# Will this change to a Trainium2 kernel pass its check?

The kernel runs 3 model parts in a row (beit, qwen317, starcoder3) on the 8 cores of one Trainium2 chip. It is written with Tile and Bass and kept as a source tree under src/, which a build step joins into one file. The check builds it, runs it in the instruction-level simulator with the race detector on, and compares the outputs with a reference. The source before the change passes.

## The change

~~~diff
--- a/src/beit/mix.py
+++ b/src/beit/mix.py
@@ -1,10 +1,10 @@
 from src.beit.config import DH, HEADS, TILES
-from src.beit.scores import READ
+from src.beit.scores import READ, done
 from src.common import turn
-from src.common.core import ALU
+from src.common.core import ALU, BF
 from src.common.order import after
 def turn_head(k, n, head):
-    k.pe.wait_ge(k.s[f"r{head}"], 2 * (READ + n + 1))
+    k.pe.wait_ge(k.s[f"r{head}"], done(n))
     turn.transposes(k, 2 * n + head, k["p"][:, n % 2, head, :], TILES)
     turn.copy_out(k, 2 * n + head, k["pt"][:, head, :], TILES, act=head == 1)
 def emit(k, n):
@@ -12,16 +12,19 @@
     pe.wait_ge(k.s["r2"], 2 * (READ + n))
     for head in range(HEADS):
         pe.wait_ge(k.s["tb"], 2 * n + head + 1)
+        e = slice(head * DH, head * DH + DH)
         for r in range(TILES):
-            i = pe.matmul(k.ps[2][:, head * 128 : head * 128 + 128], k["v"][:, r, head * 128 : head * 128 + 128], k["pt"][:, head, r * 128 : r * 128 + 128],
-                          start=r == 0, stop=r == TILES - 1, skip_group_check=True)
+            i = pe.matmul(k.ps[2][:, e], k["pt"][:, head, r * 128 : r * 128 + 128], k["v"][:, r, e], start=r == 0, stop=r == TILES - 1, skip_group_check=True)
     i.then_inc(k.s["a.av"], 1)
-    for head in range(HEADS):
-        mine, ones = (slice(0, DH), slice(DH, 128)) if head == 0 else (slice(DH, 128), slice(0, DH))
-        c = slice(head * 128, head * 128 + 128)
-        after(v.reciprocal(out=k["rec"][mine, 0:128], in_=k.ps[2][ones, c]), k.s["a.av"], n + 1).then_inc(dv, 1)
-    for head in range(HEADS):
-        mine = slice(0, DH) if head == 0 else slice(DH, 128)
-        i = v.tensor_tensor(out=k["mixT"][mine, n % 2, :], in0=k.ps[2][mine, head * 128 : head * 128 + 128], in1=k["rec"][mine, 0:128], op=ALU.mult)
-        after(i, dv, 4 * n + head + 1).then_inc(dv, 1)
+    v.wait_ge(k.s["r0"], done(n))
+    after(v.reciprocal(out=k["rcp"][:, n % 2, :], in_=k["psum"][:, n % 2, :]), k.s["r1"], done(n)).then_inc(dv, 1)
+    v.wait_ge(k.s["a.av"], n + 1)
+    wide = k["rcp"][:, n % 2, :].unsqueeze(2).to_broadcast([128, HEADS, DH])
+    out, ps = (t.rearrange("p (h d) -> p h d", h=HEADS) for t in (k["mixn"][:, n % 2, :], k.ps[2][:, 0:128]))
+    after(v.tensor_tensor(out=out, in0=ps, in1=wide, op=ALU.mult), dv, 2 * n + 1).then_inc(dv, 1)
+def flip(k, n):
+    k.pe.wait_ge(k.s["a.dv"], 2 * n + 2)
+    out = k.ps[2][:].bitcast(BF)[:, 512:640]
+    k.pe.transpose(out, k["mixn"][:, n % 2, :], k["ident"][:]).then_inc(k.s["a.t1"], 1)
+    after(k.act.copy(out=k["mixT"][:, n % 2, :], in_=out), k.s["a.t1"], n + 1).then_inc(k.s["a.me"], 1)
 
--- a/src/beit/oproj.py
+++ b/src/beit/oproj.py
@@ -4,7 +4,7 @@
 def emit(k, n):
     if n == 0:
         stream.need(k, W_O)
-    k.pe.wait_ge(k.s["a.dv"], 4 * n + 4)
+    k.pe.wait_ge(k.s["a.me"], n + 1)
     for h in range(2):
         i = k.pe.matmul(k.ps[2][:, h * 512 : h * 512 + 512], k["mixT"][:, n % 2, :], k["b_wo"][:, h * 512 : h * 512 + 512], start=True, stop=True)
     i.then_inc(k.s["a.op"], 1)
--- a/src/beit/plan.py
+++ b/src/beit/plan.py
@@ -4,14 +4,14 @@
 WEIGHTS = [("b_wqkv", (128, KT, 384), BF), ("b_wo", (128, 1024), BF), ("b_wup", (128, KT, HID), BF), ("b_wdn", (128, KH, 1024), BF)]
 OWNED = [("xo", (128, TILES, 128), BF), ("xb", (128, TILES, 128), F32), ("y0", (128, TILES, 128), BF), ("bl", (128, 128), F32), ("bm", (128, 128), F32)]
 ATTEND = [
-    ("x80", (OWN, 1024), BF), ("xn", (OWN, 1024), BF), ("hs0", (128, KT, OWN), BF), ("hc", (128, KT, T), BF), ("v", (128, TILES, 256), BF),
+    ("x80", (OWN, 1024), BF), ("xn", (OWN, 1024), BF), ("hs0", (128, KT, OWN), BF), ("hc", (128, KT, T), BF), ("v", (128, TILES, 128), BF),
     ("qT", (128, T), BF), ("kT", (128, T), BF), ("pb", (128, HEADS, 1152), BF), ("pt", (128, HEADS, T), BF),
-    ("rec", (128, 128), F32), ("mixT", (128, 2, 128), BF), ("nmax", (128, 2, HEADS), F32),
+    ("psum", (128, 2, HEADS), F32), ("rcp", (128, 2, HEADS), F32), ("mixn", (128, 2, 128), BF), ("mixT", (128, 2, 128), BF), ("nmax", (128, 2, HEADS), F32),
     ("st80", (OWN, 12), F32), ("mv80", (OWN, 2), F32), ("ve80", (OWN, 1), F32), ("rs80", (OWN, 1), F32),
 ]
 FFN = [("fc", (128, 2, KT, 128), BF), ("hid", (128, 2, HID), BF), ("hidT", (128, 2, KH, 128), BF)]
 ARRIVE = [("hr", (128, 2, 8, KT // 2 * OWN), BF)]
-SEMS = ("c.x", "c.xo", "c.pb", "l.dve", "l.pool", "l.pe", "l.act", "q.pe", "q.dve", "q.act", "a.sc", "a.mx", "a.av", "a.dv", "a.op", "o.pl")
+SEMS = ("c.x", "c.xo", "c.pb", "l.dve", "l.pool", "l.pe", "l.act", "q.pe", "q.dve", "q.act", "a.sc", "a.mx", "a.av", "a.dv", "a.t1", "a.me", "a.op", "o.pl")
 FAR = ("x.h0", "x.h1") + tuple(f"x.s{n}" for n in range(TILES)) + tuple(f"x.g{n}" for n in range(TILES)) + ("x.y0",)
 def place(k):
     arena.place(k, WEIGHTS, arena.WA, arena.WB)
--- a/src/beit/qkv.py
+++ b/src/beit/qkv.py
@@ -36,9 +36,7 @@
                           start=False, stop=kt == KT - 1, skip_group_check=True)
         if t >= 3:
             i.then_inc(k.s["q.pe"], 1)
-    dst = k["v"][:].rearrange("p i (a d) -> p i a d", d=64)[:, :, 0:4:3, :]
-    src = k.ps[2][:, 0:640].rearrange("p (i a d) -> p i a d", a=2, d=64)
-    k.act.wait_ge(k.s["c.dve"], 12)
-    after(k.act.copy(out=dst[:, 0:4], in_=src[:, 0:4]), k.s["q.pe"], 3).then_inc(k.s["r2"], 1)
-    after(k.dve.tensor_copy(out=dst[:, 4], in_=src[:, 4]), k.s["q.pe"], 4).then_inc(k.s["r2"], 1)
+    dst, src = k["v"][:].rearrange("p i e -> p (i e)"), k.ps[2]
+    after(k.act.copy(out=dst[:, 0:512], in_=src[:, 0:512]), k.s["q.pe"], 3).then_inc(k.s["r2"], 1)
+    after(k.dve.tensor_copy(out=dst[:, 512:640], in_=src[:, 512:640]), k.s["q.pe"], 4).then_inc(k.s["r2"], 1)
 
--- a/src/beit/scores.py
+++ b/src/beit/scores.py
@@ -1,8 +1,8 @@
-from src.beit.config import DH, HEADS, ORDER, T
+from src.beit.config import DH, ORDER, T
 from src.common.core import ACTF, ALU, AX
 from src.common.order import after
 READ = 2
-def emit(k, n, head):
+def matmul(k, n, head):
     pe, ps, i = k.pe, k.ps[head], ORDER[n]
     e = slice(head * DH, head * DH + DH)
     pe.wait_ge(k.s[f"r{head}"], 2 * (READ + n))
@@ -16,8 +16,11 @@
         pe.matmul(ps[:, a:b], k["qT"][e, i * 128 : i * 128 + 128], k["kT"][e, a:b], start=True, stop=False)
         last = pe.matmul(ps[:, a:b], k["anti"][:], k["pb"][:, head, at + a : at + b], start=False, stop=True)
     last.then_inc(k.s["a.sc"], 1)
+def soft(k, n, head):
     s, m = 2 * n + head, k["nmax"][:, n % 2, head : head + 1]
-    after(k.dve.tensor_reduce(out=m, in_=ps[:, 0:T], axis=AX.X, op=ALU.max, negate=True), k.s["a.sc"], s + 1).then_inc(k.s["a.mx"], 1)
-    i = k.act.activation(out=k["p"][:, n % 2, head, :], in_=ps[:, 0:T], func=ACTF.Exp, bias=m, scale=1.0)
+    after(k.dve.tensor_reduce(out=m, in_=k.ps[head][:, 0:T], axis=AX.X, op=ALU.max, negate=True), k.s["a.sc"], s + 1).then_inc(k.s["a.mx"], 1)
+    i = k.act.activation(out=k["p"][:, n % 2, head, :], in_=k.ps[head][:, 0:T], func=ACTF.Exp, bias=m, scale=1.0, accum_out=k["psum"][:, n % 2, head : head + 1])
     after(i, k.s["a.mx"], s + 1).then_inc(k.s[f"r{head}"], 2)
+def done(n):
+    return 2 * (READ + n + 1)
 
--- a/src/common/consts.py
+++ b/src/common/consts.py
@@ -2,16 +2,15 @@
 from src.common.order import after
 MASKED = -(2.0**100)
 SEMS = ("c.dve", "c.pool")
-DVE_ALL, POOL_ALL = 15, 4
 TABLE = [
     ("ident", (128, 128), BF), ("anti", (128, 128), BF), ("mask", (128, 128), BF), ("same", (128, 16), F32), ("mean8", (128, 128), F32),
-    ("spread", (8, 128), BF), ("ones", (1, 512), BF), ("ones32", (1, 128), F32), ("eps6", (1, 3), F32), ("eps5", (1, 3), F32), ("mhalf", (128, 4), F32), ("ones128", (128, 128), BF),
+    ("spread", (8, 128), BF), ("ones", (1, 512), BF), ("ones32", (1, 128), F32), ("eps6", (1, 3), F32), ("eps5", (1, 3), F32), ("mhalf", (128, 4), F32),
 ]
 def emit(k):
     v, g, dv, pl = k.dve, k.pool, k.s["c.dve"], k.s["c.pool"]
     fills = [(k["ident"][:], 0.0), (k["anti"][:], 0.0), (k["mask"][:], 0.0), (k["spread"][:], 0.0), (k["ones"][:], 1.0), (k["ones32"][:], 1.0),
              (k["mhalf"][:], -0.5), (k["eps6"][:], 0.0), (k["eps6"][:, 1:2], 1e-6), (k["eps5"][:], 0.0), (k["eps5"][:, 1:2], 1e-5),
-             (k["v"][:, :, 64:192], 1.0), (k["ones128"][:], 1.0)]
+             ]
     for n, (ap, value) in enumerate(fills):
         i = v.memset(ap, value)
         (after(i, dv, n) if n in (8, 10) else i).then_inc(dv, 1)
@@ -22,5 +21,5 @@
         after(g.affine_select(out=t, in_=t, compare_op=op, fill=fill, base=base, pattern=pattern, channel_multiplier=1), dv, n + 1).then_inc(pl, 1)
     after(v.tensor_reduce(out=k["same"][:], in_=k["ident"][:].rearrange("p (c t) -> p t c", t=16), axis=AX.X, op=ALU.add), pl, 1).then_inc(dv, 1)
     wide = k["same"][:].unsqueeze(1).to_broadcast([128, 8, 16])
-    after(v.tensor_scalar(out=k["mean8"][:].rearrange("p (c t) -> p c t", t=16), in0=wide, scalar1=0.125, scalar2=None, op0=ALU.mult), dv, 14).then_inc(dv, 1)
+    after(v.tensor_scalar(out=k["mean8"][:].rearrange("p (c t) -> p c t", t=16), in0=wide, scalar1=0.125, scalar2=None, op0=ALU.mult), dv, 12).then_inc(dv, 1)
 
--- a/src/qwen317/mix.py
+++ b/src/qwen317/mix.py
@@ -2,10 +2,16 @@
 from src.common.core import ALU
 from src.common.order import after
 from src.qwen317.config import HEADS
-def emit(k, j, gs, v, g):
+def divide(k, j, gs):
+    v, pn, n = k.dve, k.s["n.pn"], 128 * (j + 1)
+    sem, value = groups.free(gs)
+    after(v.reciprocal(out=k["qrc"][:, j, :], in_=k["qsum"][:, j, :]), k.s[sem], value + 2).then_inc(pn, 1)
+    for h in range(HEADS):
+        i = v.tensor_scalar(out=k["qp"][:, j, h, 0:n], in0=k["qp"][:, j, h, 0:n], scalar1=k["qrc"][:, j, h : h + 1], scalar2=None, op0=ALU.mult)
+        after(i, pn, 3 * j + 1).then_inc(pn, 1)
+def emit(k, j, v, g):
     pe, n = k.pe, j + 1
-    sem, value = groups.free(gs)
-    pe.wait_ge(k.s[sem], value + 2)
+    pe.wait_ge(k.s["n.pn"], 3 * j + 3)
     pe.wait_ge(k.s["tb"], v)
     out = k.ps[3][:].bitcast(k["qp"].dtype)[:, 0 : n * 256]
     for r in range(n):
@@ -17,12 +23,9 @@
     groups.begin(k, g)
     pe.wait_ge(k.s["tb"], v + 1)
     ps = groups.pair(k, g)
-    for at, lhs in ((0, lambda r: k["qv"][:, r, :]), (512, lambda r: k["ones128"][:])):
-        for r in range(n):
-            i = pe.matmul(ps[:, at : at + 256], lhs(r), k["qpt"][:, r * 256 : r * 256 + 256], start=r == 0, stop=r == n - 1)
+    for r in range(n):
+        i = pe.matmul(ps[:, 0:256], k["qraw"][:, r, 384:512], k["qpt"][:, r * 256 : r * 256 + 256], start=r == 0, stop=r == n - 1)
     i.then_inc(k.s["mm"], 1)
-    sem, value = groups.free(g)
-    after(k.dve.reciprocal(out=k["qrec"][:], in_=ps[:, 512:768]), k.s["mm"], g + 1).then_inc(k.s[sem], 1)
-    i = k.dve.tensor_tensor(out=k["qmixT"][:, j, :], in0=ps[:, 0:256], in1=k["qrec"][:], op=ALU.mult)
-    after(i, k.s[sem], value + 1).then_inc(k.s[sem], 1)
+    sem, _ = groups.free(g)
+    after(k.dve.tensor_copy(out=k["qmixT"][:, j, :], in_=ps[:, 0:256]), k.s["mm"], g + 1).then_inc(k.s[sem], 2)
 
--- a/src/qwen317/plan.py
+++ b/src/qwen317/plan.py
@@ -1,15 +1,15 @@
 from src.common import arena
 from src.common.core import BF, F32
 from src.qwen317.config import CHUNKS, HALF, HEADS, HID, KH, KT
-TABLES = [("cos", (128, CHUNKS, 64), BF), ("sin", (128, CHUNKS, 64), BF), ("rot1", (128, CHUNKS, 2, 128), F32), ("rot2", (128, CHUNKS, 2, 128), F32)]
+TABLES = [("cos", (128, CHUNKS, 64), BF), ("sin", (128, CHUNKS, 64), BF), ("rot1", (128, CHUNKS, 384), BF), ("rot2", (128, CHUNKS, 384), BF)]
 OWNED = [("qx2", (128, CHUNKS, 256), F32), ("y1", (128, CHUNKS, 256), BF)]
 ATTEND = [
-    ("qraw", (128, 512), F32), ("qa", (128, 384), F32), ("qb", (128, 384), F32), ("qrow", (128, 384), BF), ("qkT", (128, CHUNKS, 3, 128), BF),
-    ("qv", (128, CHUNKS, 128), BF), ("qpt", (128, 512), BF), ("qmixT", (128, 2, 256), BF),
-    ("qsq", (128, 128), BF), ("qss", (128, CHUNKS, 4), F32), ("qrs", (128, CHUNKS, 4), F32), ("qsc", (128, CHUNKS, 2), F32), ("qnm", (128, CHUNKS, 2), F32), ("qbi", (128, CHUNKS, 2), F32),
+    ("qraw", (128, CHUNKS, 512), BF), ("qa", (128, CHUNKS, 384), BF), ("qb", (128, CHUNKS, 384), BF), ("qrow", (128, CHUNKS, 384), BF), ("qkT", (128, CHUNKS, 3, 128), BF),
+    ("qpt", (128, 512), BF), ("qmixT", (128, 2, 256), BF),
+    ("qsq", (128, 3, 128), BF), ("qsum", (128, CHUNKS, 2), F32), ("qrc", (128, CHUNKS, 2), F32), ("qss", (128, CHUNKS, 4), F32), ("qrs", (128, CHUNKS, 4), F32), ("qsc", (128, CHUNKS, 2), F32), ("qnm", (128, CHUNKS, 2), F32), ("qbi", (128, CHUNKS, 2), F32),
 ]
 FFN = [("qc0", (128, KT, 128), BF), ("qc1", (128, KT, 128), BF), ("qhid", (128, 2, HALF), BF), ("qhidT", (128, 2, KH, 128), BF)]
-SEMS = ("n.cs", "n.rot", "n.act", "n.dv", "n.pl", "n.ex", "n.hid")
+SEMS = ("n.cs", "n.rot", "n.act", "n.dv", "n.pl", "n.ex", "n.pn")
 FAR = ("x.q0", "x.q1", "x.qs0", "x.qs1", "x.qf0", "x.qf1", "x.y1")
 def place(k):
     arena.place(k, ATTEND, arena.WC, arena.WD)
@@ -18,7 +18,6 @@
     arena.place(k, [("q_wdn", (128, KH, 2048), BF)], arena.WA, arena.WB)
     at = arena.place(k, FFN, arena.LIVE + 8 * arena.KIB, arena.END)
     arena.place(k, [("qsil", (128, 2, HALF), F32)], at, arena.END)
-    arena.place(k, [("qrec", (128, 256), F32)], at, arena.END)
     arena.place(k, [("qp", (128, CHUNKS, HEADS, 256), BF)], arena.RSX + 14 * arena.KIB, arena.PART)
     arena.place(k, [(f"qr{j}", (128, 8, 256), BF) for j in range(CHUNKS)], arena.AGX + 10 * arena.KIB, arena.RSX)
     for j, at in ((0, 0), (1, 10)):
--- a/src/qwen317/qkv.py
+++ b/src/qwen317/qkv.py
@@ -3,7 +3,7 @@
 from src.common.order import after
 from src.qwen317.config import DH, EPS, KT, SCALE
 from src.qwen317.plan import W_QKV
-DV, PL = 6, 7
+DV = 7
 def matmul(k, j, g, w):
     unfold.emit(k, k[f"qc{j}"][:], k[f"qr{j}"][:], KT, f"x.q{j}", 16)
     groups.begin(k, g)
@@ -15,46 +15,29 @@
 def rotate(k, j, g):
     v, p, dv, pl, act = k.dve, k.pool, k.s["n.dv"], k.s["n.pl"], k.s["n.act"]
     sem, value = groups.free(g)
-    d0, p0, a0 = DV * j, PL * j, 3 * j
-    if j:
-        k.act.wait_ge(pl, p0)
-        k.act.wait_ge(dv, d0)
-    after(k.act.copy(out=k["qraw"][:], in_=groups.pair(k, g)[:, 0:512]), k.s["mm"], g + 1).then_inc(k.s[sem], 2)
+    d0, a0, ps = DV * j, 4 * j, groups.pair(k, g)
+    raw, qa, qb = k["qraw"][:, j, :], k["qa"][:, j, :], k["qb"][:, j, :]
+    after(k.act.copy(out=raw, in_=ps[:, 0:512]), k.s["mm"], g + 1).then_inc(act, 1)
     for h in range(3):
-        i = k.act.activation(out=k["qsq"][:], in_=k["qraw"][:, h * DH : h * DH + DH], func=ACTF.Square, accum_out=k["qss"][:, j, h : h + 1])
-        after(i, k.s[sem], value + 2) if h == 0 else after(i, act, a0 + h)
-        i.then_inc(act, 1)
-    raw = k["qraw"][:, 0:384].rearrange("p (h s d) -> p h s d", h=3, s=2)
-    qa, qb = (k[t][:].rearrange("p (h s d) -> p h s d", h=3, s=2) for t in ("qa", "qb"))
-    r1, r2 = (k[r][:, j].rearrange("p q (s d) -> p q s d", s=2) for r in ("rot1", "rot2"))
+        i = k.act.activation(out=k["qsq"][:, h, :], in_=ps[:, h * DH : h * DH + DH], func=ACTF.Square, accum_out=k["qss"][:, j, h : h + 1])
+        (after(i, act, a0 + 1) if h == 0 else i).then_inc(*((k.s[sem], 2) if h == 2 else (act, 1)))
     if j == 0:
-        v.wait_ge(k.s["n.rot"], 10)
-    two = [128, 2, 64]
-    wide = k["rot1"][:, j, 0, :].unsqueeze(1).to_broadcast([128, 2, 128])
-    flat = lambda t: k[t][:, 0:256].rearrange("p (h d) -> p h d", h=2)
-    after(v.tensor_tensor(out=flat("qa"), in0=flat("qraw"), in1=wide, op=ALU.mult), k.s[sem], value + 2).then_inc(dv, 1)
+        v.wait_ge(k.s["n.rot"], 18)
+    halves = lambda t: t.rearrange("p (h s d) -> p h s d", h=3, s=2)
+    r2 = k["rot2"][:, j, :].rearrange("p (h s d) -> p h s d", h=3, s=2)
+    after(v.tensor_tensor(out=qa, in0=raw[:, 0:384], in1=k["rot1"][:, j, :], op=ALU.mult), act, a0 + 1).then_inc(dv, 1)
     for s in range(2):
-        v.tensor_tensor(out=qb[:, 0:2, s, :], in0=raw[:, 0:2, 1 - s, :], in1=r2[:, 0, s, :].unsqueeze(1).to_broadcast(two), op=ALU.mult).then_inc(dv, 1)
-    if j:
-        v.wait_ge(k.s["tp"], TURN_ROWS[0] + 1)
-    after(v.tensor_tensor(out=k["qrow"][:, 0:256], in0=k["qa"][:, 0:256], in1=k["qb"][:, 0:256], op=ALU.add), dv, d0 + 3).then_inc(dv, 1)
-    p.wait_ge(k.s[sem], value + 2)
-    p.tensor_tensor(out=k["qa"][:, 256:384], in0=k["qraw"][:, 256:384], in1=k["rot1"][:, j, 1, :], op=ALU.mult).then_inc(pl, 1)
-    for s in range(2):
-        p.tensor_tensor(out=qb[:, 2, s, :], in0=raw[:, 2, 1 - s, :], in1=r2[:, 1, s, :], op=ALU.mult).then_inc(pl, 1)
-    after(p.tensor_tensor(out=k["qa"][:, 256:384], in0=k["qa"][:, 256:384], in1=k["qb"][:, 256:384], op=ALU.add), pl, p0 + 3).then_inc(pl, 1)
-    p.tensor_copy(out=k["qv"][:, j, :], in_=k["qraw"][:, 384:512]).then_inc(pl, 1)
+        v.tensor_tensor(out=halves(qb)[:, :, s, :], in0=halves(raw[:, 0:384])[:, :, 1 - s, :], in1=r2[:, :, s, :], op=ALU.mult).then_inc(dv, 1)
     i = v.tensor_scalar(out=k["qss"][:, j, 0:3], in0=k["qss"][:, j, 0:3], scalar1=1.0 / DH, scalar2=EPS, op0=ALU.mult, op1=ALU.add)
-    after(i, act, a0 + 3).then_inc(dv, 1)
-    after(p.tensor_tensor(out=k["qrs"][:, j, 0:3], in0=k["qss"][:, j, 0:3], in1=k["mhalf"][:, 0:3], op=ALU.pow), dv, d0 + 5).then_inc(pl, 1)
-    if j:
-        p.wait_ge(k.s["tp"], TURN_ROWS[0] + 1)
-    i = p.tensor_scalar(out=k["qrow"][:, 256:384], in0=k["qa"][:, 256:384], scalar1=k["qrs"][:, j, 2:3], scalar2=None, op0=ALU.mult)
-    after(i, pl, p0 + 6).then_inc(pl, 1)
-    after(v.tensor_scalar(out=k["qsc"][:, j, :], in0=k["qrs"][:, j, 0:2], scalar1=SCALE, scalar2=None, op0=ALU.mult), pl, p0 + 6).then_inc(dv, 1)
+    after(i, k.s[sem], value + 2).then_inc(dv, 1)
+    after(p.tensor_tensor(out=k["qrs"][:, j, 0:3], in0=k["qss"][:, j, 0:3], in1=k["mhalf"][:, 0:3], op=ALU.pow), dv, d0 + 4).then_inc(pl, 1)
+    after(v.tensor_tensor(out=k["qrow"][:, j, :], in0=qa, in1=qb, op=ALU.add), dv, d0 + 3).then_inc(dv, 1)
+    v.wait_ge(pl, j + 1)
+    row = k["qrow"][:, j, 256:384]
+    after(v.tensor_scalar(out=row, in0=row, scalar1=k["qrs"][:, j, 2:3], scalar2=None, op0=ALU.mult), dv, d0 + 5).then_inc(dv, 1)
+    v.tensor_scalar(out=k["qsc"][:, j, :], in0=k["qrs"][:, j, 0:2], scalar1=SCALE, scalar2=None, op0=ALU.mult).then_inc(dv, 1)
 def turn_rows(k, j, v):
-    k.pe.wait_ge(k.s["n.dv"], DV * j + 4)
-    k.pe.wait_ge(k.s["n.pl"], PL * j + 7)
-    turn.emit(k, v, k["qkT"][:, j].rearrange("p h t -> p (h t)"), k["qrow"][:], 3)
+    k.pe.wait_ge(k.s["n.dv"], DV * j + 6)
+    turn.emit(k, v, k["qkT"][:, j].rearrange("p h t -> p (h t)"), k["qrow"][:, j, :], 3)
 TURN_ROWS = (15, 16)
 
--- a/src/qwen317/scores.py
+++ b/src/qwen317/scores.py
@@ -17,6 +17,7 @@
     after(k.dve.tensor_tensor(out=k["qbi"][:, j, :], in0=k["qnm"][:, j, :], in1=k["qsc"][:, j, :], op=ALU.mult), k.s["n.ex"], 2 * j + 1).then_inc(k.s["n.ex"], 1)
     sem, _ = groups.free(g)
     for h in range(HEADS):
-        i = k.act.activation(out=k["qp"][:, j, h, 0:n], in_=ps[:, h * 256 : h * 256 + n], func=ACTF.Exp, bias=k["qbi"][:, j, h : h + 1], scale=k["qsc"][:, j, h : h + 1])
+        i = k.act.activation(out=k["qp"][:, j, h, 0:n], in_=ps[:, h * 256 : h * 256 + n], func=ACTF.Exp, bias=k["qbi"][:, j, h : h + 1], scale=k["qsc"][:, j, h : h + 1],
+                             accum_out=k["qsum"][:, j, h : h + 1])
         after(i, k.s["n.ex"], 2 * j + 2).then_inc(k.s[sem], 1)
 
--- a/src/qwen317/tables.py
+++ b/src/qwen317/tables.py
@@ -7,13 +7,15 @@
     g, rot = k.pool, k.s["n.rot"]
     g.wait_ge(k.s["n.cs"], 32)
     g.wait_ge(k.s["c.act"], 1)
-    gain = k["gqk"][:].rearrange("p (q s d) -> p q s d", q=2, s=2)
     for j in range(CHUNKS):
-        r1, r2 = (k[r][:, j].rearrange("p q (s d) -> p q s d", s=2) for r in ("rot1", "rot2"))
-        cos, sin = (k[c][:, j, :].unsqueeze(1).to_broadcast([128, 2, 64]) for c in ("cos", "sin"))
-        for s in range(2):
-            g.tensor_tensor(out=r1[:, :, s, :], in0=gain[:, :, s, :], in1=cos, op=ALU.mult).then_inc(rot, 1)
-            g.tensor_tensor(out=r2[:, :, s, :], in0=gain[:, :, 1 - s, :], in1=sin, op=ALU.mult).then_inc(rot, 1)
-        g.wait_ge(rot, 5 * j + 4)
+        r1, r2 = (k[r][:, j, :].rearrange("p (h s d) -> p h s d", h=3, s=2) for r in ("rot1", "rot2"))
+        for heads, at in (((0, 2), 0), ((2, 3), 128)):
+            n = heads[1] - heads[0]
+            cos, sin = (k[c][:, j, :].unsqueeze(1).to_broadcast([128, n, 64]) for c in ("cos", "sin"))
+            for s in range(2):
+                gain = lambda half: k["gqk"][:, at + half * 64 : at + half * 64 + 64].unsqueeze(1).to_broadcast([128, n, 64])
+                g.tensor_tensor(out=r1[:, slice(*heads), s, :], in0=gain(s), in1=cos, op=ALU.mult).then_inc(rot, 1)
+                g.tensor_tensor(out=r2[:, slice(*heads), s, :], in0=gain(1 - s), in1=sin, op=ALU.mult).then_inc(rot, 1)
+        g.wait_ge(rot, 9 * j + 8)
         g.tensor_scalar(out=r2[:, :, 0, :], in0=r2[:, :, 0, :], scalar1=-1.0, scalar2=None, op0=ALU.mult).then_inc(rot, 1)
 
--- a/src/schedule.py
+++ b/src/schedule.py
@@ -34,16 +34,27 @@
     for name, count in arrived + sent:
         k.pool.wait_ge(k.s[name], 16 * count)
 def beit_layer(k):
-    scores.emit(k, 0, 0)
-    scores.emit(k, 0, 1)
+    for head in range(2):
+        scores.matmul(k, 0, head)
+        scores.soft(k, 0, head)
     k.pe.wait_ge(k.s["c.act"], 1)
     for n in range(5):
-        for head in range(2):
-            if n < 4:
-                scores.emit(k, n + 1, head)
-            mix.turn_head(k, n, head)
+        if n < 4:
+            scores.matmul(k, n + 1, 0)
+        if n:
+            mix.flip(k, n - 1)
+        if n < 4:
+            scores.soft(k, n + 1, 0)
+        mix.turn_head(k, n, 0)
+        if n:
+            oproj.emit(k, n - 1)
+        mix.turn_head(k, n, 1)
+        if n < 4:
+            scores.matmul(k, n + 1, 1)
+            scores.soft(k, n + 1, 1)
         mix.emit(k, n)
-        oproj.emit(k, n)
+    mix.flip(k, 4)
+    oproj.emit(k, 4)
     for n in range(5):
         unit_mid(k, n, n, 1 + n // 2)
     up.emit(k, 0, 0)
@@ -81,10 +92,12 @@
         q_qkv.turn_rows(k, j, q_qkv.TURN_ROWS[j])
     q_scores.emit(k, 0, 12, q_qkv.TURN_ROWS[0])
     q_scores.emit(k, 1, 13, q_qkv.TURN_ROWS[1])
-    q_mix.emit(k, 0, 12, 17, 14)
+    q_mix.divide(k, 0, 12)
+    q_mix.emit(k, 0, 17, 14)
     q_oproj.emit(k, 0, 0, 14, 15, 10)
     q_oproj.emit(k, 0, 1, 14, 16, 11)
-    q_mix.emit(k, 1, 13, 18, 17)
+    q_mix.divide(k, 1, 13)
+    q_mix.emit(k, 1, 18, 17)
     q_oproj.emit(k, 1, 0, 17, 18, 12)
     q_oproj.emit(k, 1, 1, 17, 19, 13)
     for j, (u, sends) in enumerate(((10, 5), (11, 4))):
~~~

## Review

The change rewrites the attention tail of two layers, moves semaphore counts and alters tile sizes, but nothing of src/ outside the diff has been printed. In which order does the unchanged schedule emit the beit and qwen317 parts, and what comes before and after them?

~~~text
$ cat -n src/schedule.py | sed -n '1,80p'
1	from src import setup
2	from src.beit import ln_in, mid, mix, oproj, out, plan as beit, qkv, scores, down, up
3	from src.common import arena, stream, vectors
4	from src.qwen317 import down as q_down, gate_up, ln_in as q_in, mid as q_mid, mix as q_mix, oproj as q_oproj, out as q_out
5	from src.qwen317 import plan as qwen, qkv as q_qkv, scores as q_scores, tables
6	from src.starcoder3 import down as s_down, ln_in as s_in, out as s_out, plan as star, up as s_up
7	def run(k):
8	    nc = k.nc
9	    with arena.slab(nc):
10	        setup.place(k)
11	        setup.semaphores(k)
12	        with k.tc.tile_critical(name="stack"):
13	            body(k)
14	        for n, name in enumerate(("y0", "y1", "y2")):
15	            nc.sync.dma_start(out=k.outs[n][:, :], in_=k.dram[name][:, :])
16	def body(k):
17	    setup.loads(k)
18	    first = stream.issue(k, 0, beit.loads(k) + qwen.loads(k))
19	    first = stream.issue(k, first, qwen.loads_ffn(k, [("a.op", 5), ("hs0", 16), ("hs1", 16)], [("mm", 10)]))
20	    stream.issue(k, first, star.loads(k, [("mm", 20)], [("mm", 24)]))
21	    setup.constants(k)
22	    ln_in.emit(k)
23	    ln_in.unfold(k)
24	    qkv.open_rows(k)
25	    qkv.emit(k)
26	    vectors.head_gains(k)
27	    mid.prepare(k)
28	    tables.emit(k)
29	    beit_layer(k)
30	    qwen_layer(k)
31	    star_layer(k)
32	    arrived = [("x.y0", 5), ("x.y1", 4), ("x.y2", 6)]
33	    sent = [("ys", 15), ("hs0", 7), ("hs1", 6)] + [(f"ls{n}", 6) for n in range(4)]
34	    for name, count in arrived + sent:
35	        k.pool.wait_ge(k.s[name], 16 * count)
36	def beit_layer(k):
37	    scores.emit(k, 0, 0)
38	    scores.emit(k, 0, 1)
39	    k.pe.wait_ge(k.s["c.act"], 1)
40	    for n in range(5):
41	        for head in range(2):
42	            if n < 4:
43	                scores.emit(k, n + 1, head)
44	            mix.turn_head(k, n, head)
45	        mix.emit(k, n)
46	        oproj.emit(k, n)
47	    for n in range(5):
48	        unit_mid(k, n, n, 1 + n // 2)
49	    up.emit(k, 0, 0)
50	    up.emit(k, 1, 1)
51	    up.turn_hidden(k, 0, 0, 10)
52	    down.emit(k, 0, 2, 10, 5)
53	    up.turn_hidden(k, 1, 1, 11)
54	    down.emit(k, 1, 3, 11, 6)
55	    up.emit(k, 2, 4)
56	    up.emit(k, 3, 5)
57	    up.turn_hidden(k, 2, 4, 12)
58	    down.emit(k, 2, 6, 12, 7)
59	    up.turn_hidden(k, 3, 5, 13)
60	    down.emit(k, 3, 7, 13, 8)
61	    up.emit(k, 4, 8)
62	    up.turn_hidden(k, 4, 8, 14)
63	    down.emit(k, 4, 9, 14, 9)
64	    for j, (u, sends) in enumerate(((5, 3), (6, 4))):
65	        out.total(k, j, u, True)
66	        out.collect(k, j, u)
67	        q_in.stats(k, j, u)
68	        q_in.mean(k, j, u)
69	        q_in.gather(k, j, u, sends)
70	    for n in range(2, 5):
71	        out.total(k, n, 5 + n, False)
72	        out.collect(k, n, 5 + n)
73	def unit_mid(k, n, u, sends):
74	    mid.total(k, n, u)
75	    mid.mean(k, n, u)
76	    mid.gather(k, n, u, sends)
77	def qwen_layer(k):
78	    for j in range(2):
79	        q_qkv.matmul(k, j, 10 + j, 5 + j)
80	        q_qkv.rotate(k, j, 10 + j)
~~~

The group numbers 10 + j of the qwen317 qkv part are known from src/schedule.py, but not the guards behind them. Which semaphore and value does groups.free give, and what does groups.begin wait for?

~~~text
$ cat -n src/common/groups.py | sed -n '1,16p'
1	from src.common.order import RING, after
2	USED = 7
3	def pair(k, g):
4	    return k.ps[g % 3]
5	def free(g):
6	    return RING[g % 3], 2 * (USED + g // 3)
7	def begin(k, g):
8	    sem, value = free(g)
9	    k.pe.wait_ge(k.s[sem], value)
10	def tokens(k, outs, lhs, rhs, kt, first=True):
11	    for i in range(kt):
12	        for n, out in enumerate(outs):
13	            last = k.pe.matmul(out, lhs(i), rhs(i, n), start=first and i == 0, stop=i == kt - 1)
14	    last.then_inc(k.s["mm"], 1)
15	def add_row(k, out, row):
16	    k.pe.matmul(out, k["ones"][:, 0:128], row, start=True, stop=False)
~~~

Hazards: n.act raised three times per chunk by the new rotate against a base of 4*j; c.dve losing two increments; n.hid, DVE_ALL and POOL_ALL removed; bank ps[2] shared by flip; accum_out. Who else touches n.act, n.hid, DVE_ALL and POOL_ALL in src/?

~~~text
$ grep -rnE 'n\.act|n\.hid|n\.pl|n\.dv|DVE_ALL|POOL_ALL|ones128|"qv"|"qrec"|"rec"|"qraw"' src
src/qwen317/mix.py:20:    for at, lhs in ((0, lambda r: k["qv"][:, r, :]), (512, lambda r: k["ones128"][:])):
src/qwen317/mix.py:25:    after(k.dve.reciprocal(out=k["qrec"][:], in_=ps[:, 512:768]), k.s["mm"], g + 1).then_inc(k.s[sem], 1)
src/qwen317/mix.py:26:    i = k.dve.tensor_tensor(out=k["qmixT"][:, j, :], in0=ps[:, 0:256], in1=k["qrec"][:], op=ALU.mult)
src/qwen317/plan.py:7:    ("qraw", (128, 512), F32), ("qa", (128, 384), F32), ("qb", (128, 384), F32), ("qrow", (128, 384), BF), ("qkT", (128, CHUNKS, 3, 128), BF),
src/qwen317/plan.py:8:    ("qv", (128, CHUNKS, 128), BF), ("qpt", (128, 512), BF), ("qmixT", (128, 2, 256), BF),
src/qwen317/plan.py:12:SEMS = ("n.cs", "n.rot", "n.act", "n.dv", "n.pl", "n.ex", "n.hid")
src/qwen317/plan.py:21:    arena.place(k, [("qrec", (128, 256), F32)], at, arena.END)
src/qwen317/qkv.py:16:    v, p, dv, pl, act = k.dve, k.pool, k.s["n.dv"], k.s["n.pl"], k.s["n.act"]
src/qwen317/qkv.py:22:    after(k.act.copy(out=k["qraw"][:], in_=groups.pair(k, g)[:, 0:512]), k.s["mm"], g + 1).then_inc(k.s[sem], 2)
src/qwen317/qkv.py:24:        i = k.act.activation(out=k["qsq"][:], in_=k["qraw"][:, h * DH : h * DH + DH], func=ACTF.Square, accum_out=k["qss"][:, j, h : h + 1])
src/qwen317/qkv.py:27:    raw = k["qraw"][:, 0:384].rearrange("p (h s d) -> p h s d", h=3, s=2)
src/qwen317/qkv.py:35:    after(v.tensor_tensor(out=flat("qa"), in0=flat("qraw"), in1=wide, op=ALU.mult), k.s[sem], value + 2).then_inc(dv, 1)
src/qwen317/qkv.py:42:    p.tensor_tensor(out=k["qa"][:, 256:384], in0=k["qraw"][:, 256:384], in1=k["rot1"][:, j, 1, :], op=ALU.mult).then_inc(pl, 1)
src/qwen317/qkv.py:46:    p.tensor_copy(out=k["qv"][:, j, :], in_=k["qraw"][:, 384:512]).then_inc(pl, 1)
src/qwen317/qkv.py:56:    k.pe.wait_ge(k.s["n.dv"], DV * j + 4)
src/qwen317/qkv.py:57:    k.pe.wait_ge(k.s["n.pl"], PL * j + 7)
src/common/consts.py:5:DVE_ALL, POOL_ALL = 15, 4
src/common/consts.py:8:    ("spread", (8, 128), BF), ("ones", (1, 512), BF), ("ones32", (1, 128), F32), ("eps6", (1, 3), F32), ("eps5", (1, 3), F32), ("mhalf", (128, 4), F32), ("ones128", (128, 128), BF),
src/common/consts.py:14:             (k["v"][:, :, 64:192], 1.0), (k["ones128"][:], 1.0)]
src/beit/mix.py:22:        after(v.reciprocal(out=k["rec"][mine, 0:128], in_=k.ps[2][ones, c]), k.s["a.av"], n + 1).then_inc(dv, 1)
src/beit/mix.py:25:        i = v.tensor_tensor(out=k["mixT"][mine, n % 2, :], in0=k.ps[2][mine, head * 128 : head * 128 + 128], in1=k["rec"][mine, 0:128], op=ALU.mult)
src/beit/plan.py:9:    ("rec", (128, 128), F32), ("mixT", (128, 2, 128), BF), ("nmax", (128, 2, HEADS), F32),
src/setup.py:12:    qwen.place(k)
~~~

That grep covers n.act and n.hid, while the beit and start-up counters remain. Which lines of src/ raise or wait on c.dve, c.pool, c.act, a.dv, a.av, a.op and n.rot?

~~~text
$ grep -rnE 'c\.dve|c\.pool|c\.act|a\.dv|a\.av|a\.op|n\.rot|"q\.pe"|"n\.ex"|n\.pn' src
src/qwen317/tables.py:7:    g, rot = k.pool, k.s["n.rot"]
src/qwen317/tables.py:9:    g.wait_ge(k.s["c.act"], 1)
src/qwen317/plan.py:12:SEMS = ("n.cs", "n.rot", "n.act", "n.dv", "n.pl", "n.ex", "n.hid")
src/qwen317/scores.py:16:    after(k.dve.tensor_reduce(out=k["qnm"][:, j, :], in_=s, axis=AX.X, op=ALU.max, negate=True), k.s["mm"], g + 1).then_inc(k.s["n.ex"], 1)
src/qwen317/scores.py:17:    after(k.dve.tensor_tensor(out=k["qbi"][:, j, :], in0=k["qnm"][:, j, :], in1=k["qsc"][:, j, :], op=ALU.mult), k.s["n.ex"], 2 * j + 1).then_inc(k.s["n.ex"], 1)
src/qwen317/scores.py:21:        after(i, k.s["n.ex"], 2 * j + 2).then_inc(k.s[sem], 1)
src/qwen317/qkv.py:31:        v.wait_ge(k.s["n.rot"], 10)
src/schedule.py:19:    first = stream.issue(k, first, qwen.loads_ffn(k, [("a.op", 5), ("hs0", 16), ("hs1", 16)], [("mm", 10)]))
src/schedule.py:39:    k.pe.wait_ge(k.s["c.act"], 1)
src/common/consts.py:4:SEMS = ("c.dve", "c.pool")
src/common/consts.py:11:    v, g, dv, pl = k.dve, k.pool, k.s["c.dve"], k.s["c.pool"]
src/common/vectors.py:11:SEMS = ("c.ga", "c.vec", "c.row", "c.pe", "c.gT", "c.act")
src/common/vectors.py:35:    k.pe.wait_ge(k.s["c.pool"], 1)
src/common/vectors.py:43:    k.pe.wait_ge(k.s["c.pool"], 4)
src/common/vectors.py:55:    after(k.act.copy(out=k["gqk"][:], in_=out), k.s["c.pe"], GROUPS + 2).then_inc(k.s["c.act"], 1)
src/beit/mix.py:11:    pe, v, dv = k.pe, k.dve, k.s["a.dv"]
src/beit/mix.py:18:    i.then_inc(k.s["a.av"], 1)
src/beit/mix.py:22:        after(v.reciprocal(out=k["rec"][mine, 0:128], in_=k.ps[2][ones, c]), k.s["a.av"], n + 1).then_inc(dv, 1)
src/beit/plan.py:14:SEMS = ("c.x", "c.xo", "c.pb", "l.dve", "l.pool", "l.pe", "l.act", "q.pe", "q.dve", "q.act", "a.sc", "a.mx", "a.av", "a.dv", "a.op", "o.pl")
src/beit/scores.py:13:        pe.wait_ge(k.s["c.pool"], 2)
src/beit/qkv.py:28:                i.then_inc(k.s["q.pe"], 1)
src/beit/qkv.py:30:        after(k.act.mul(k["qT"][:, a:b], k.ps[0][:, at : at + b - a], SCALE), k.s["q.pe"], 1).then_inc(k.s["r0"], 1)
src/beit/qkv.py:31:        after(k.dve.tensor_copy(out=k["kT"][:, a:b], in_=k.ps[1][:, at : at + b - a]), k.s["q.pe"], 2).then_inc(k.s["r1"], 1)
src/beit/qkv.py:38:            i.then_inc(k.s["q.pe"], 1)
src/beit/qkv.py:41:    k.act.wait_ge(k.s["c.dve"], 12)
src/beit/qkv.py:42:    after(k.act.copy(out=dst[:, 0:4], in_=src[:, 0:4]), k.s["q.pe"], 3).then_inc(k.s["r2"], 1)
src/beit/qkv.py:43:    after(k.dve.tensor_copy(out=dst[:, 4], in_=src[:, 4]), k.s["q.pe"], 4).then_inc(k.s["r2"], 1)
src/beit/oproj.py:7:    k.pe.wait_ge(k.s["a.dv"], 4 * n + 4)
src/beit/oproj.py:10:    i.then_inc(k.s["a.op"], 1)
src/beit/oproj.py:11:    parts.pack(k, k.ps[2], ("a.op", n + 1), "r2", n)
~~~

The groups file takes RING and after from src/common/order.py. Do after and the semaphore helpers there add increments or change a wait value?

~~~text
$ cat -n src/common/order.py | sed -n '1,13p'
1	GE = "sem-ge"
2	RING = ("r0", "r1", "r2")
3	PARTS = 4
4	SHARED = RING + ("mm", "tp", "tb", "uf", "ow.pe", "ow.dv", "ow.pl") + tuple(f"ls{n}" for n in range(PARTS)) + ("hs0", "hs1")
5	def alloc(k, names):
6	    for n in names:
7	        k.s[n] = k.tc.alloc_semaphore(n.replace(".", "_"))
8	def alloc_far(k, names):
9	    for n in names:
10	        k.s[n] = k.tc.alloc_semaphore(n.replace(".", "_"), fresh=True)
11	def after(inst, sem, value):
12	    inst.wait_op(sem, value, GE)
13	    return inst
~~~

The diff of src/qwen317/qkv.py names the rewritten rotate, and the unchanged version decides the counts. How many n.act increments does the old rotate make per chunk, and against which base?

~~~text
$ cat -n src/qwen317/qkv.py | sed -n '1,59p'
1	from src.common import groups, stream, turn, unfold
2	from src.common.core import ACTF, ALU
3	from src.common.order import after
4	from src.qwen317.config import DH, EPS, KT, SCALE
5	from src.qwen317.plan import W_QKV
6	DV, PL = 6, 7
7	def matmul(k, j, g, w):
8	    unfold.emit(k, k[f"qc{j}"][:], k[f"qr{j}"][:], KT, f"x.q{j}", 16)
9	    groups.begin(k, g)
10	    if j == 0:
11	        for load in W_QKV:
12	            stream.need(k, load)
13	    k.pe.wait_ge(k.s["uf"], w + 1)
14	    groups.tokens(k, [groups.pair(k, g)[:, 0:512]], lambda kt: k[f"qc{j}"][:, kt, :], lambda kt, _: k["q_wqkv"][:, kt, :], KT)
15	def rotate(k, j, g):
16	    v, p, dv, pl, act = k.dve, k.pool, k.s["n.dv"], k.s["n.pl"], k.s["n.act"]
17	    sem, value = groups.free(g)
18	    d0, p0, a0 = DV * j, PL * j, 3 * j
19	    if j:
20	        k.act.wait_ge(pl, p0)
21	        k.act.wait_ge(dv, d0)
22	    after(k.act.copy(out=k["qraw"][:], in_=groups.pair(k, g)[:, 0:512]), k.s["mm"], g + 1).then_inc(k.s[sem], 2)
23	    for h in range(3):
24	        i = k.act.activation(out=k["qsq"][:], in_=k["qraw"][:, h * DH : h * DH + DH], func=ACTF.Square, accum_out=k["qss"][:, j, h : h + 1])
25	        after(i, k.s[sem], value + 2) if h == 0 else after(i, act, a0 + h)
26	        i.then_inc(act, 1)
27	    raw = k["qraw"][:, 0:384].rearrange("p (h s d) -> p h s d", h=3, s=2)
28	    qa, qb = (k[t][:].rearrange("p (h s d) -> p h s d", h=3, s=2) for t in ("qa", "qb"))
29	    r1, r2 = (k[r][:, j].rearrange("p q (s d) -> p q s d", s=2) for r in ("rot1", "rot2"))
30	    if j == 0:
31	        v.wait_ge(k.s["n.rot"], 10)
32	    two = [128, 2, 64]
33	    wide = k["rot1"][:, j, 0, :].unsqueeze(1).to_broadcast([128, 2, 128])
34	    flat = lambda t: k[t][:, 0:256].rearrange("p (h d) -> p h d", h=2)
35	    after(v.tensor_tensor(out=flat("qa"), in0=flat("qraw"), in1=wide, op=ALU.mult), k.s[sem], value + 2).then_inc(dv, 1)
36	    for s in range(2):
37	        v.tensor_tensor(out=qb[:, 0:2, s, :], in0=raw[:, 0:2, 1 - s, :], in1=r2[:, 0, s, :].unsqueeze(1).to_broadcast(two), op=ALU.mult).then_inc(dv, 1)
38	    if j:
39	        v.wait_ge(k.s["tp"], TURN_ROWS[0] + 1)
40	    after(v.tensor_tensor(out=k["qrow"][:, 0:256], in0=k["qa"][:, 0:256], in1=k["qb"][:, 0:256], op=ALU.add), dv, d0 + 3).then_inc(dv, 1)
41	    p.wait_ge(k.s[sem], value + 2)
42	    p.tensor_tensor(out=k["qa"][:, 256:384], in0=k["qraw"][:, 256:384], in1=k["rot1"][:, j, 1, :], op=ALU.mult).then_inc(pl, 1)
43	    for s in range(2):
44	        p.tensor_tensor(out=qb[:, 2, s, :], in0=raw[:, 2, 1 - s, :], in1=r2[:, 1, s, :], op=ALU.mult).then_inc(pl, 1)
45	    after(p.tensor_tensor(out=k["qa"][:, 256:384], in0=k["qa"][:, 256:384], in1=k["qb"][:, 256:384], op=ALU.add), pl, p0 + 3).then_inc(pl, 1)
46	    p.tensor_copy(out=k["qv"][:, j, :], in_=k["qraw"][:, 384:512]).then_inc(pl, 1)
47	    i = v.tensor_scalar(out=k["qss"][:, j, 0:3], in0=k["qss"][:, j, 0:3], scalar1=1.0 / DH, scalar2=EPS, op0=ALU.mult, op1=ALU.add)
48	    after(i, act, a0 + 3).then_inc(dv, 1)
49	    after(p.tensor_tensor(out=k["qrs"][:, j, 0:3], in0=k["qss"][:, j, 0:3], in1=k["mhalf"][:, 0:3], op=ALU.pow), dv, d0 + 5).then_inc(pl, 1)
50	    if j:
51	        p.wait_ge(k.s["tp"], TURN_ROWS[0] + 1)
52	    i = p.tensor_scalar(out=k["qrow"][:, 256:384], in0=k["qa"][:, 256:384], scalar1=k["qrs"][:, j, 2:3], scalar2=None, op0=ALU.mult)
53	    after(i, pl, p0 + 6).then_inc(pl, 1)
54	    after(v.tensor_scalar(out=k["qsc"][:, j, :], in0=k["qrs"][:, j, 0:2], scalar1=SCALE, scalar2=None, op0=ALU.mult), pl, p0 + 6).then_inc(dv, 1)
55	def turn_rows(k, j, v):
56	    k.pe.wait_ge(k.s["n.dv"], DV * j + 4)
57	    k.pe.wait_ge(k.s["n.pl"], PL * j + 7)
58	    turn.emit(k, v, k["qkT"][:, j].rearrange("p h t -> p (h t)"), k["qrow"][:], 3)
59	TURN_ROWS = (15, 16)
~~~

The grep showed that n.act is used in src/qwen317/qkv.py and in the SEMS list; the listing of that file shows three raises a chunk on the old base 3*j, and the diff sets the new base to 4*j. Which semaphores does src/common raise through formatted or passed names, so that n.act could rise there too?

~~~text
$ grep -rnE 'then_inc\(|k\.s\[f' src/common
src/common/parts.py:8:            eng.wait_ge(k.s[f"ls{q % PARTS}"], 16 * (q // PARTS))
src/common/parts.py:10:        after(i, k.s[ready[0]], ready[1]).then_inc(k.s[release], 1)
src/common/parts.py:12:    k.pool.wait_ge(k.s[filled[0]], filled[1])
src/common/turn.py:8:    i.then_inc(k.s["tp"], 1)
src/common/turn.py:12:    after(i, k.s["tp"], v + 1).then_inc(k.s["tb"], 1)
src/common/groups.py:14:    last.then_inc(k.s["mm"], 1)
src/common/stream.py:4:        k.s[f"w{r}"] = k.tc.alloc_semaphore(f"w{r}")
src/common/stream.py:8:        sem = k.s[f"w{load % RING}"]
src/common/stream.py:13:        k.sp.dma_start(out=dst, in_=src).then_inc(sem, 16)
src/common/stream.py:16:    k.pe.wait_ge(k.s[f"w{load % RING}"], 16 * (load // RING + 1))
src/common/consts.py:17:        (after(i, dv, n) if n in (8, 10) else i).then_inc(dv, 1)
src/common/consts.py:22:        after(g.affine_select(out=t, in_=t, compare_op=op, fill=fill, base=base, pattern=pattern, channel_multiplier=1), dv, n + 1).then_inc(pl, 1)
src/common/consts.py:23:    after(v.tensor_reduce(out=k["same"][:], in_=k["ident"][:].rearrange("p (c t) -> p t c", t=16), axis=AX.X, op=ALU.add), pl, 1).then_inc(dv, 1)
src/common/consts.py:25:    after(v.tensor_scalar(out=k["mean8"][:].rearrange("p (c t) -> p c t", t=16), in0=wide, scalar1=0.125, scalar2=None, op0=ALU.mult), dv, 14).then_inc(dv, 1)
src/common/vectors.py:29:                            in_=k.ins[name].rearrange("(h c j) -> c h j", h=h, c=8)).then_inc(k.s[sem], 16)
src/common/vectors.py:32:        queue.dma_start(out=k["row_" + name][:], in_=k.ins[name].rearrange("(o w) -> o w", o=1)).then_inc(k.s["c.row"], 16)
src/common/vectors.py:39:    i.then_inc(k.s["c.pe"], 1)
src/common/vectors.py:40:    after(k.dve.tensor_copy(out=k["gT"][:], in_=out), k.s["c.pe"], 1).then_inc(k.s["c.gT"], 1)
src/common/vectors.py:46:        k.pe.matmul(out, k["spread"][:], k["vecs"][:, n * STEP : n * STEP + STEP], start=True, stop=True).then_inc(k.s["c.pe"], 1)
src/common/vectors.py:47:        after(k.act.copy(out=k["gains"][:, n * STEP : n * STEP + STEP], in_=out), k.s["c.pe"], n + 2).then_inc(k.s[f"r{n // 2}"], 1)
src/common/vectors.py:54:    i.then_inc(k.s["c.pe"], 1)
src/common/vectors.py:55:    after(k.act.copy(out=k["gqk"][:], in_=out), k.s["c.pe"], GROUPS + 2).then_inc(k.s["c.act"], 1)
src/common/unfold.py:6:    after(i, k.s[recv], count).then_inc(k.s["uf"], 1)
src/common/norms.py:13:    i.then_inc(k.s["ow.pe"], steps)
src/common/norms.py:18:    i.then_inc(dv, 1)
src/common/norms.py:19:    after(v.bn_aggr(out=k["mv"][:, 0:2], in_=k["st6"][:, 0 : 6 * len(halves)]), dv, 10 * u + 3).then_inc(dv, 1)
src/common/norms.py:22:    v.tensor_scalar(out=k["mv"][:, 2:3], in0=m, scalar1=-1.0, scalar2=None, op0=ALU.mult).then_inc(dv, 1)
src/common/norms.py:27:    k.pe.matmul(ps, k["mean8"][:], k["mv"][:], start=False, stop=True).then_inc(k.s["ow.pe"], 1)
src/common/norms.py:29:    after(i, k.s["ow.pe"], 3 * u + 2).then_inc(k.s["ow.dv"], 1)
src/common/norms.py:33:    after(i, k.s["ow.dv"], 10 * u + 6).then_inc(k.s["ow.pl"], 1)
src/common/norms.py:39:    i.then_inc(k.s["ow.dv"], 1)
src/common/norms.py:42:    after(i, k.s["ow.dv"], 10 * u + 7).then_inc(k.s["ow.dv"], 1)
src/common/norms.py:45:    after(i, k.s["ow.dv"], 10 * u + 2).then_inc(k.s["ow.dv"], 3)
src/common/norms.py:50:    k.pe.matmul(ps, k["mean8"][:], k["mv"][:, 0:1], start=False, stop=True).then_inc(k.s["ow.pe"], 1)
src/common/norms.py:51:    after(k.dve.tensor_copy(out=k["ve"][:], in_=ps), k.s["ow.pe"], 3 * u + 2).then_inc(k.s["ow.dv"], 1)
src/common/norms.py:58:    i.then_inc(k.s["ow.dv"], 2)
src/common/norms.py:64:    i.then_inc(k.s["ow.pe"], 1)
src/common/norms.py:66:        k.dve.wait_ge(k.s[f"hs{u % 2}"], 16 * sends)
src/common/norms.py:67:    after(k.dve.tensor_copy(out=k["hs"][:, u % 2, 0:w], in_=arena.own_rows(k, 0, w)), k.s["ow.pe"], 3 * u + 3).then_inc(k.s["ow.dv"], 2)
~~~

The layer folders, and unusual ways to raise or set a semaphore, remain. Which lines of src/ use an f-string, a variable or a set, clear or add form of a semaphore?

~~~text
$ grep -rnE 'k\.s\[(f|[a-z_]+\])|sem_(set|clear|inc|add)|\.sem_|k\.s\.|semaphore' src
src/starcoder3/up.py:21:        after(k.act.activation(out=k["shid"][:, j, n, :], in_=out, func=ACTF.Gelu_apprx_tanh), k.s["mm"], g + 1).then_inc(k.s[sem], 1)
src/starcoder3/up.py:24:    k.pe.wait_ge(k.s[sem], value + 1 + half)
src/qwen317/mix.py:8:    pe.wait_ge(k.s[sem], value + 2)
src/qwen317/mix.py:25:    after(k.dve.reciprocal(out=k["qrec"][:], in_=ps[:, 512:768]), k.s["mm"], g + 1).then_inc(k.s[sem], 1)
src/qwen317/mix.py:27:    after(i, k.s[sem], value + 1).then_inc(k.s[sem], 1)
src/qwen317/scores.py:21:        after(i, k.s["n.ex"], 2 * j + 2).then_inc(k.s[sem], 1)
src/qwen317/qkv.py:22:    after(k.act.copy(out=k["qraw"][:], in_=groups.pair(k, g)[:, 0:512]), k.s["mm"], g + 1).then_inc(k.s[sem], 2)
src/qwen317/qkv.py:25:        after(i, k.s[sem], value + 2) if h == 0 else after(i, act, a0 + h)
src/qwen317/qkv.py:35:    after(v.tensor_tensor(out=flat("qa"), in0=flat("qraw"), in1=wide, op=ALU.mult), k.s[sem], value + 2).then_inc(dv, 1)
src/qwen317/qkv.py:41:    p.wait_ge(k.s[sem], value + 2)
src/qwen317/gate_up.py:19:    after(k.act.activation(out=k["qsil"][:, half, :], in_=ps[:, 0:HALF], func=ACTF.Silu), k.s["mm"], g + 1).then_inc(k.s[sem], 1)
src/qwen317/gate_up.py:21:    after(i, k.s[sem], value + 1).then_inc(k.s[sem], 1)
src/qwen317/gate_up.py:24:    k.pe.wait_ge(k.s[sem], value + 2)
src/qwen317/oproj.py:9:    k.pe.wait_ge(k.s[sem], value + 2)
src/schedule.py:11:        setup.semaphores(k)
src/schedule.py:35:        k.pool.wait_ge(k.s[name], 16 * count)
src/common/parts.py:8:            eng.wait_ge(k.s[f"ls{q % PARTS}"], 16 * (q // PARTS))
src/common/parts.py:10:        after(i, k.s[ready[0]], ready[1]).then_inc(k.s[release], 1)
src/common/parts.py:12:    k.pool.wait_ge(k.s[filled[0]], filled[1])
src/common/groups.py:9:    k.pe.wait_ge(k.s[sem], value)
src/common/stream.py:4:        k.s[f"w{r}"] = k.tc.alloc_semaphore(f"w{r}")
src/common/stream.py:8:        sem = k.s[f"w{load % RING}"]
src/common/stream.py:12:            k.sp.wait_ge(k.s[name], value)
src/common/stream.py:16:    k.pe.wait_ge(k.s[f"w{load % RING}"], 16 * (load // RING + 1))
src/common/order.py:7:        k.s[n] = k.tc.alloc_semaphore(n.replace(".", "_"))
src/common/order.py:10:        k.s[n] = k.tc.alloc_semaphore(n.replace(".", "_"), fresh=True)
src/common/vectors.py:29:                            in_=k.ins[name].rearrange("(h c j) -> c h j", h=h, c=8)).then_inc(k.s[sem], 16)
src/common/vectors.py:47:        after(k.act.copy(out=k["gains"][:, n * STEP : n * STEP + STEP], in_=out), k.s["c.pe"], n + 2).then_inc(k.s[f"r{n // 2}"], 1)
src/common/exchange.py:6:    k.pool.remote_dma_broadcast_einops(slots, part, k.s[recv], k.s[sent], rearrange=SCATTER, sizes={"t": 16, "c": 8, "j": 128})
src/common/exchange.py:8:    k.pool.remote_dma_broadcast_einops(every, mine, k.s[recv], k.s[sent], repeat=GATHER)
src/common/exchange.py:10:    k.pool.remote_dma_broadcast_einops(rows, mine, k.s[recv], k.s[sent], repeat=COLLECT, sizes={"t": 16, "c": 8, "j": 128})
src/common/unfold.py:6:    after(i, k.s[recv], count).then_inc(k.s["uf"], 1)
src/common/norms.py:10:    k.pe.wait_ge(k.s[recv], 16 * pieces)
src/common/norms.py:66:        k.dve.wait_ge(k.s[f"hs{u % 2}"], 16 * sends)
src/beit/mix.py:7:    k.pe.wait_ge(k.s[f"r{head}"], 2 * (READ + n + 1))
src/beit/ln_in.py:44:        k.pool.wait_ge(k.s[sem], count)
src/beit/ln_in.py:51:            after(k.act.copy(out=dst, in_=src), k.s[f"x.h{kt // 4}"], 16).then_inc(k.s["q.act"], 1)
src/beit/ln_in.py:53:            after(k.dve.tensor_copy(out=dst, in_=src), k.s[f"x.h{kt // 4}"], 16).then_inc(k.s["q.dve"], 1)
src/beit/up.py:19:    after(k.act.activation(out=k["hid"][:, n % 2, :], in_=out, func=ACTF.Gelu_apprx_tanh), k.s["mm"], g + 1).then_inc(k.s[sem], 2)
src/beit/up.py:22:    k.pe.wait_ge(k.s[sem], value + 2)
(47 lines in all)
~~~

The earlier grep of c.dve showed one wait outside src/common/consts.py, at src/beit/qkv.py line 41. Which instruction counts does consts.emit itself wait for, before and after the two fills are removed?

~~~text
$ cat -n src/common/consts.py | sed -n '1,25p'
1	from src.common.core import ALU, AX, BF, F32
2	from src.common.order import after
3	MASKED = -(2.0**100)
4	SEMS = ("c.dve", "c.pool")
5	DVE_ALL, POOL_ALL = 15, 4
6	TABLE = [
7	    ("ident", (128, 128), BF), ("anti", (128, 128), BF), ("mask", (128, 128), BF), ("same", (128, 16), F32), ("mean8", (128, 128), F32),
8	    ("spread", (8, 128), BF), ("ones", (1, 512), BF), ("ones32", (1, 128), F32), ("eps6", (1, 3), F32), ("eps5", (1, 3), F32), ("mhalf", (128, 4), F32), ("ones128", (128, 128), BF),
9	]
10	def emit(k):
11	    v, g, dv, pl = k.dve, k.pool, k.s["c.dve"], k.s["c.pool"]
12	    fills = [(k["ident"][:], 0.0), (k["anti"][:], 0.0), (k["mask"][:], 0.0), (k["spread"][:], 0.0), (k["ones"][:], 1.0), (k["ones32"][:], 1.0),
13	             (k["mhalf"][:], -0.5), (k["eps6"][:], 0.0), (k["eps6"][:, 1:2], 1e-6), (k["eps5"][:], 0.0), (k["eps5"][:, 1:2], 1e-5),
14	             (k["v"][:, :, 64:192], 1.0), (k["ones128"][:], 1.0)]
15	    for n, (ap, value) in enumerate(fills):
16	        i = v.memset(ap, value)
17	        (after(i, dv, n) if n in (8, 10) else i).then_inc(dv, 1)
18	    picks = [("ident", ALU.not_equal, 1.0, 0, [[-1, 128]]), ("anti", ALU.not_equal, 1.0, -127, [[1, 128]]),
19	             ("mask", ALU.is_ge, MASKED, 0, [[-1, 128]]), ("spread", ALU.not_equal, 1.0, 0, [[-1, 8], [0, 16]])]
20	    for n, (name, op, fill, base, pattern) in enumerate(picks):
21	        t = k[name][:] if n < 3 else k[name][:].rearrange("c (d t) -> c d t", t=16)
22	        after(g.affine_select(out=t, in_=t, compare_op=op, fill=fill, base=base, pattern=pattern, channel_multiplier=1), dv, n + 1).then_inc(pl, 1)
23	    after(v.tensor_reduce(out=k["same"][:], in_=k["ident"][:].rearrange("p (c t) -> p t c", t=16), axis=AX.X, op=ALU.add), pl, 1).then_inc(dv, 1)
24	    wide = k["same"][:].unsqueeze(1).to_broadcast([128, 8, 16])
25	    after(v.tensor_scalar(out=k["mean8"][:].rearrange("p (c t) -> p c t", t=16), in0=wide, scalar1=0.125, scalar2=None, op0=ALU.mult), dv, 14).then_inc(dv, 1)
~~~

The grep showed parts.pack called from src/beit/oproj.py line 11 with a.op and r2. On which engines does src/common/parts.py copy out, and by how much does it raise r2?

~~~text
$ cat -n src/common/parts.py | sed -n '1,13p'
1	from src.common import exchange
2	from src.common.core import BF
3	from src.common.order import PARTS, after
4	TABLE = [("part", (128, PARTS, 1024), BF)]
5	def pack(k, ps, ready, release, q):
6	    for eng, copy, a in ((k.act, k.act.copy, 0), (k.dve, k.dve.tensor_copy, 512)):
7	        if q >= PARTS:
8	            eng.wait_ge(k.s[f"ls{q % PARTS}"], 16 * (q // PARTS))
9	        i = copy(out=k["part"][:, q % PARTS, a : a + 512], in_=ps[:, a : a + 512])
10	        after(i, k.s[ready[0]], ready[1]).then_inc(k.s[release], 1)
11	def send(k, filled, q, slots, recv):
12	    k.pool.wait_ge(k.s[filled[0]], filled[1])
13	    exchange.scatter(k, slots, k["part"][:, q % PARTS, :], recv, f"ls{q % PARTS}")
~~~

One order risk in beit is bank ps[2]. What does src/beit/oproj.py wait for around its two matmuls and the send?

~~~text
$ cat -n src/beit/oproj.py | sed -n '1,12p'
1	from src.beit.plan import W_O
2	from src.beit.scores import READ
3	from src.common import parts, stream
4	def emit(k, n):
5	    if n == 0:
6	        stream.need(k, W_O)
7	    k.pe.wait_ge(k.s["a.dv"], 4 * n + 4)
8	    for h in range(2):
9	        i = k.pe.matmul(k.ps[2][:, h * 512 : h * 512 + 512], k["mixT"][:, n % 2, :], k["b_wo"][:, h * 512 : h * 512 + 512], start=True, stop=True)
10	    i.then_inc(k.s["a.op"], 1)
11	    parts.pack(k, k.ps[2], ("a.op", n + 1), "r2", n)
12	    parts.send(k, ("r2", 2 * (READ + n + 1)), n, k[f"bs{n}"][:], f"x.s{n}")
~~~

oproj raises r2 twice through parts.pack. The decisive count remains n.act: base 4*j against three raises a chunk. Does the check stop there?

## Verdict

1. The change rewrites src/qwen317/qkv.py rotate. Before, three Squares raised n.act once each, base a0 = 3*j (lines 18 to 26); the copy raised the ring semaphore.
2. Now the copy raises n.act by 1, and Squares 0 and 1 by 1 each; Square 2 raises the ring by 2 instead. That is three a chunk, but a0 = 4*j. The grep for n.act over src/ showed rotate and SEMS; the printed raises show no other source.
3. For j=1, n.act is 3, then 4 after the copy. Square 0 on ACT waits for a0+1 = 5, as does DVE's qa product. The later raises stand behind that Square on ACT, so neither proceeds: a deadlock.
4. Open: how many raises an accum_out call makes. The start value of n.act was not shown; zero is likely.
5. c.dve: 11 fills plus same give 12, which mean8 awaits; the wait outside src/common/consts.py (qkv line 41) goes. n.rot: 9 a chunk, wait 18.
6. ps[2]: mix waits r2, flip waits a.dv 2n+2, oproj waits a.me n+1, pack raises r2 twice.

Forecast: deadlock.

## The check

~~~text
tile_stack_beit_qwen317_starcoder3.py: 44 modules, 1163 lines
E   concourse.bass_interp.DeadlockException: Deadlock detected!
Core 0 deadlocked waiting for Sem129 (mm), sem=12 is_ge 20 in I-308
Core 0 deadlocked waiting for Sem171 (n_dv), sem=7 is_ge 11 in I-1374
Core 0 deadlocked waiting for Sem170 (n_act), sem=4 is_ge 5 in I-1370
Core 0 deadlocked waiting for Sem171 (n_dv), sem=7 is_ge 13 in I-1380
Core 0 deadlocked waiting for Sem170 (n_act), sem=4 is_ge 5 in I-1367
(cores stuck: [0, 1, 2, 3, 4, 5, 6, 7]; every core's waits and its program are in check.log)
1 failed
~~~

## Finding the cause

The run confirmed the deadlock: on core 0 two waits on n_act stand at 4 against 5, while the n_dv and mm waits stand behind them, and all 8 cores are stuck. This patch changes the base in rotate to three raises a chunk. Does the whole kernel then pass, including the ring raise on Square 2?

The message names n_act at 4 where 5 is awaited, by I-1370 and I-1367. In src/qwen317/qkv.py rotate the copy and Squares 0 and 1 raise n.act by one each, while Square 2 raises the ring semaphore by 2. Chunk 0 therefore leaves 3 and the copy of chunk 1 makes 4. The changed line "d0, a0, ps = DV * j, 4 * j, groups.pair(k, g)" sets a0 to 4 for chunk 1, so Square 0 on ACT and the qa product on DVE wait for a0 + 1 = 5. The next raise is Square 0 itself, so it never comes. The n_dv waits for 11 and 13 at 7 need the second chunk's DVE work, and the mm wait for 20 at 12 needs later groups.

~~~diff
--- a/src/qwen317/qkv.py
+++ b/src/qwen317/qkv.py
@@ -15,7 +15,7 @@
 def rotate(k, j, g):
     v, p, dv, pl, act = k.dve, k.pool, k.s["n.dv"], k.s["n.pl"], k.s["n.act"]
     sem, value = groups.free(g)
-    d0, a0, ps = DV * j, 4 * j, groups.pair(k, g)
+    d0, a0, ps = DV * j, 3 * j, groups.pair(k, g)
     raw, qa, qb = k["qraw"][:, j, :], k["qa"][:, j, :], k["qb"][:, j, :]
     after(k.act.copy(out=raw, in_=ps[:, 0:512]), k.s["mm"], g + 1).then_inc(act, 1)
     for h in range(3):
~~~

The kernel likely passes: chunk 1 waits for n.act 4, which its own copy reaches after the three raises of chunk 0. The risk that remains is a race on qss, which DVE reads after Square 2's ring raise alone.

~~~text
tile_stack_beit_qwen317_starcoder3.py: 44 modules, 1163 lines
Relative error of output 0 in the simulator: 3.349e-03
Relative error of output 1 in the simulator: 4.796e-03
Relative error of output 2 in the simulator: 5.375e-03
1 passed
~~~

## Why

In src/qwen317/qkv.py, the changed rotate raises n.act three times per chunk: once for the copy into qraw and once for each of Squares 0 and 1. Square 2 raises the ring semaphore by 2 instead. The base a0 nevertheless became 4*j, so in chunk 1 Square 0 on ACT and the qa product on DVE waited for 5. The run deadlocked with all eight cores stuck; the waits printed for core 0 show n_act at 4 where 5 was awaited. Replacing 4*j with 3*j, and nothing else, made the kernel pass, which isolates the base as the cause. In these runs, rotate held where the base of its n.act waits advanced per chunk by the three raises made there, as also in the source before the change, and deadlocked where it advanced by four.

Read before the verdict: src/schedule.py:1-80, src/common/groups.py:1-16, src/common/order.py:1-13, src/qwen317/qkv.py:1-59, src/common/consts.py:1-25, src/common/parts.py:1-13, src/beit/oproj.py:1-12.
